# Will this change to a Trainium2 kernel pass its check?

The kernel runs 3 model parts in a row (pe, gru, lumina) on the 8 cores of one Trainium2 chip. It is written with Tile and Bass and kept as a source tree under src/, which a build step joins into one file. The check builds it, runs it in the instruction-level simulator with the race detector on, and compares the outputs with a reference. The source before the change passes.

## The change

~~~diff
--- a/src/common/exchange.py
+++ b/src/common/exchange.py
@@ -2,13 +2,13 @@
 class Exchange:
     def __init__(self, kit):
         self.kit = kit
-    def _send(self, out, src, **pattern):
+    def _send(self, out, src, hold=False, **pattern):
         with self.kit.tc.collective(replica_groups=ALL, shared_outs=[out], sems=1) as cc:
             (arrived,) = cc.sems
             inc = cc.remote_dma_broadcast_einops(out, src, remote_sem=arrived, **pattern)
-            cc.wait_inc(arrived, inc, acquire=[out])
-    def gather(self, out, src, pattern):
-        self._send(out, src, repeat=pattern)
+            cc.wait_inc(arrived, inc, acquire=[out], block_collective=hold)
+    def gather(self, out, src, pattern, hold=False):
+        self._send(out, src, hold, repeat=pattern)
     def scatter(self, out, src, pattern):
         self._send(out, src, rearrange=pattern)
 
--- a/src/common/rank0.py
+++ b/src/common/rank0.py
@@ -2,23 +2,28 @@
 from src.common.names import ALL, BF, CORES, ENG
 def _route(core, rank, node):
     return get_cc_xor_peer_info(core, rank, node_id_4=node)
-def to_rank0(kit, name, src, rows, store, order, engine=ENG.Pool):
-    tc, nc = kit.tc, kit.nc
-    queue = {ENG.Pool: nc.gpsimd, ENG.SP: nc.sync}[engine]
-    parts = nc.dram_tensor(f"{name}_parts", [CORES - 1, *rows], BF)
-    every = parts[tuple(slice(None) for _ in parts.shape)]
-    with tc.collective(replica_groups=ALL, shared_outs=[every], sems=1, stream=name, alternate_barrier_sems=True) as cc:
-        (arrived,) = cc.sems
-        for arm in tc.SwitchCoreId(list(dict.fromkeys([ENG.Pool, engine]))):
-            rank = arm.logical % CORES
-            if rank:
-                to = _route(arm.logical, rank, arm.node_id_4)
-                cc.remote_dma(
-                    every[rank - 1].rearrange(order), src, remote_sem=arrived, pid=to.peer_pid, routing_id=to.peer_routing_id, dma_engine_mask=to.peer_dma_mask
-                )
-            else:
-                masks = [_route(arm.logical ^ r, r, arm.node_id_4).peer_dma_mask for r in range(1, CORES)]
-                cc.wait_entry_barrier(synchronizes=[every])
-                cc.wait_inc(arrived, sum(bin(m).count("1") for m in masks), acquire=[every])
-                store(queue, every)
+class ToRank0:
+    def __init__(self, kit, name, rows, order):
+        self.kit, self.name, self.order = kit, name, order
+        parts = kit.nc.dram_tensor(f"{name}_parts", [CORES - 1, *rows], BF)
+        self.parts = parts[tuple(slice(None) for _ in parts.shape)]
+    def send(self, src):
+        tc = self.kit.tc
+        with tc.collective(replica_groups=ALL, shared_outs=[self.parts], sems=1, stream=self.name, alternate_barrier_sems=True) as cc:
+            (arrived,) = cc.sems
+            for arm in tc.SwitchCoreId([ENG.Pool]):
+                rank = arm.logical % CORES
+                if rank:
+                    to = _route(arm.logical, rank, arm.node_id_4)
+                    out = self.parts[rank - 1].rearrange(self.order)
+                    cc.remote_dma(out, src, remote_sem=arrived, pid=to.peer_pid, routing_id=to.peer_routing_id, dma_engine_mask=to.peer_dma_mask)
+                else:
+                    masks = [_route(arm.logical ^ r, r, arm.node_id_4).peer_dma_mask for r in range(1, CORES)]
+                    cc.wait_entry_barrier(synchronizes=[self.parts])
+                    cc.wait_inc(arrived, sum(bin(m).count("1") for m in masks), acquire=[self.parts])
+    def store(self, engine, write):
+        queue = {ENG.Pool: self.kit.nc.gpsimd, ENG.SP: self.kit.nc.sync}[engine]
+        for arm in self.kit.tc.SwitchCoreId([engine]):
+            if arm.logical % CORES == 0:
+                write(queue, self.parts)
 
--- a/src/gru/outputs.py
+++ b/src/gru/outputs.py
@@ -1,6 +1,6 @@
 from src.common.names import ALU, BF, ENG, F32, P
 from src.common.norms import ColumnNorm
-from src.common.rank0 import to_rank0
+from src.common.rank0 import ToRank0
 from src.gru.config import D, KD, LAST, ROWS, SEQ, STEPS
 from src.gru.drive import tokens
 from src.lumina.config import EPS
@@ -40,13 +40,15 @@
     for k in range(KD):
         turned = L.turn(rows[:ROWS, P * k : P * k + P], gru.yT[:, k, :], after=[mark], mark=k == KD - 1)
     return L.act("copy", out=gru.ytok[:], in_=rows[:ROWS, :D], after=[turned])
-def send(kit):
+def send_and_store(kit):
     gru = kit.gru
     out = kit.outs[1][:, :].rearrange("(t s j) f -> s t j f", s=8, j=SEQ)
     for t in range(STEPS):
         kit.nc.sync.dma_start(out=out[0, t], in_=gru.ytok[SEQ * t : SEQ * t + SEQ, :])
-    def store(queue, parts):
+    def write(queue, parts):
         for t in range(STEPS):
             queue.dma_start(out=out[1:8, t].rearrange("s j f -> j s f"), in_=parts[:, SEQ * t : SEQ * t + SEQ].rearrange("s j f -> j s f"))
-    to_rank0(kit, "gru", gru.ytok[:], [ROWS, D], store, "p f -> p f", ENG.SP)
+    to = ToRank0(kit, "gru", [ROWS, D], "p f -> p f")
+    to.send(gru.ytok[:])
+    to.store(ENG.Pool, write)
 
--- a/src/lumina/back.py
+++ b/src/lumina/back.py
@@ -47,5 +47,5 @@
 def gather(kit):
     lu = kit.lumina
     lu.h2all = kit.arena.tile("lu_h2all", [P, 8, KD * OWN], BF)
-    kit.exchange.gather(lu.h2all[:], lu.h2[:].rearrange("p k t -> p (k t)"), "R p c -> S p R c")
+    kit.exchange.gather(lu.h2all[:], lu.h2[:].rearrange("p k t -> p (k t)"), "R p c -> S p R c", hold=True)
 
--- a/src/lumina/finish.py
+++ b/src/lumina/finish.py
@@ -1,6 +1,6 @@
 from src.common.lanes import Lanes
 from src.common.names import ALU, BF, ENG, F32, P
-from src.common.rank0 import to_rank0
+from src.common.rank0 import ToRank0
 from src.common.warm import warm
 from src.gru.config import SEQ
 from src.lumina.config import D, HALVES, KD, KX, OWN
@@ -18,7 +18,7 @@
         for i in range(HALVES):
             here = slice(KX * i, KX * i + KX)
             bank = psum[:, i, :n]
-            mark = L.group(bank, ((kit.const.ident[:], lu.parts[:, r, n * i : n * i + n]) for r in range(8)))
+            mark = L.group(bank, ((kit.const.ident[:], lu.parts[i][:, r, :]) for r in range(8)))
             src = bank.rearrange("p (k t) -> p k t", k=KX)
             mark = L.dve("tensor_tensor", out=sums[:, here], in0=src, in1=mod(kit, 5)[:, here, None].to_broadcast(half), op=ALU.mult, after=[mark])
             mark = L.dve("tensor_tensor", out=yT[:, here], in0=sums[:, here], in1=lu.x2[:, here], op=ALU.add, after=[mark])
@@ -27,13 +27,15 @@
                 turned = L.turn(rows[:, P * k : P * k + P], yT[:, KX * i + k, :], after=[mark], mark=k == KX - 1)
             out, src = lu.ytok[:, P * KX * i : P * KX * (i + 1)], rows[:, : P * KX]
             L.act("copy", out=out, in_=src, after=[turned]) if i else L.dve("tensor_copy", out=out, in_=src, after=[turned])
-def send(kit):
+def send_and_store(kit):
     ytok = kit.lumina.ytok
     out = kit.outs[2][:, :].rearrange("(t s j) f -> s t j f", s=8, j=SEQ)
     for t in range(OWN // SEQ):
         kit.nc.scalar.dma_start(out=out[0, t], in_=ytok[SEQ * t : SEQ * t + SEQ, :])
-    def store(queue, parts):
+    def write(queue, parts):
         for t in range(OWN // SEQ):
             queue.dma_start(out=out[1:8, t].rearrange("s j f -> j s f"), in_=parts[:, SEQ * t : SEQ * t + SEQ].rearrange("s j f -> j s f"))
-    to_rank0(kit, "lu", ytok[:], [OWN, D], store, "p f -> p f", ENG.SP)
+    to = ToRank0(kit, "lu", [OWN, D], "p f -> p f")
+    to.send(ytok[:])
+    to.store(ENG.SP, write)
 
--- a/src/lumina/front.py
+++ b/src/lumina/front.py
@@ -23,7 +23,7 @@
 def gather(kit):
     lu = kit.lumina
     lu.nall = kit.arena.tile("lu_nall", [P, 8, KX * OWN], BF)
-    kit.exchange.gather(lu.nall[:], kit.gru.n[:].rearrange("p k t -> p (k t)"), "R p c -> S p R c")
+    kit.exchange.gather(lu.nall[:], kit.gru.n[:].rearrange("p k t -> p (k t)"), "R p c -> S p R c", hold=True)
 def run(kit):
     f = Front(kit)
     with f.L.section():
--- a/src/lumina/mlp.py
+++ b/src/lumina/mlp.py
@@ -1,18 +1,31 @@
 from src.common.lanes import Lanes, Ring
 from src.common.names import ACTF, ALU, BF, F32, P
 from src.common.warm import warm
-from src.lumina.config import KD, KF, OWN, T
-def run(kit):
-    arena, lu = kit.arena, kit.lumina
-    L = Lanes(kit, "lumina_mlp")
-    psum = arena.bank("lu_mlp", [P, 8, 512], F32)
-    banks = Ring([psum[:, i] for i in range(7)])
-    hid = arena.tile("lu_hid", [P, KF, T], BF)
-    gates = Ring([t for t in (arena.tile("lu_gate", [P, T], F32, i, 2) for i in range(2))])
-    lu.part = arena.tile("lu_part", [P, 8, KD, OWN], BF)
-    h2 = lu.h2all[:].rearrange("p r (k t) -> p k r t", k=KD)
-    with L.section():
-        warm(L, psum[:, 7], lu.wdown[:, 0, 0:512], 8)
+from src.lumina.config import HALVES, KD, KF, KX, OWN, T
+class Mlp:
+    def __init__(self, kit):
+        arena, lu = kit.arena, kit.lumina
+        self.kit = kit
+        self.hid = arena.tile("lu_hid", [P, KF, T], BF)
+        self.gates = Ring([arena.tile("lu_gate", [P, T], F32, i, 2) for i in range(2)])
+        self.part = [arena.tile("lu_part", [P, 8, KX, OWN], BF, i, HALVES) for i in range(HALVES)]
+        lu.parts = [arena.tile("lu_parts", [P, 8, KX * OWN], BF, i, HALVES) for i in range(HALVES)]
+    def first_half(self):
+        lu = self.kit.lumina
+        L = Lanes(self.kit, "lumina_mlp")
+        psum = self.kit.arena.bank("lu_mlp", [P, 5, 512], F32)
+        banks = Ring([psum[:, i] for i in range(4)])
+        with L.section():
+            warm(L, psum[:, 4], lu.wdown[:, 0, 0:512], 8)
+            self._down(L, banks, 0, self._up(L, banks))
+    def second_half(self):
+        L = Lanes(self.kit, "lumina_mlp2")
+        psum = self.kit.arena.bank("lu_mlp2", [P, 3, 512], F32)
+        with L.section():
+            self._down(L, Ring([psum[:, i] for i in range(3)]), 1, [])
+    def _up(self, L, banks):
+        lu = self.kit.lumina
+        h2 = lu.h2all[:].rearrange("p r (k t) -> p k r t", k=KD)
         made = []
         for m in range(KF):
             at, bank, free = banks.take()
@@ -20,20 +33,24 @@
             for i in range(2):
                 pairs = ((lu.wgu[:, k, i, P * m : P * m + P], h2[:, k]) for k in range(KD))
                 mark = L.group(both[:, i], pairs, after=free)
-            slot, gate, used = gates.take()
+            slot, gate, used = self.gates.take()
             silu = L.act("activation", out=gate[:], in_=bank[:, :T], func=ACTF.Silu, after=[mark, *used])
-            made.append(L.dve("tensor_tensor", out=hid[:, m], in0=gate[:], in1=bank[:, T:], op=ALU.mult, after=[silu]))
-            gates.give(slot, made[-1])
+            made.append(L.dve("tensor_tensor", out=self.hid[:, m], in0=gate[:], in1=bank[:, T:], op=ALU.mult, after=[silu]))
+            self.gates.give(slot, made[-1])
             banks.give(at, made[-1])
-        for m in range(KD):
+        return made
+    def _down(self, L, banks, half, made):
+        lu = self.kit.lumina
+        for m in range(KX):
+            cols = slice(P * (KX * half + m), P * (KX * half + m) + P)
             at, bank, free = banks.take()
             for k in range(KF):
-                mark = L.pe("matmul", bank[:, :T], lhsT=lu.wdown[:, k, P * m : P * m + P], rhs=hid[:, k], start=k == 0, stop=k == KF - 1, after=[made[k], *free], mark=k == KF - 1)
-            out, src = lu.part[:, :, m, :], bank[:, :T].rearrange("p (s t) -> p s t", s=8)
+                after = [*made[k : k + 1], *free]
+                mark = L.pe("matmul", bank[:, :T], lhsT=lu.wdown[:, k, cols], rhs=self.hid[:, k], start=k == 0, stop=k == KF - 1, after=after, mark=k == KF - 1)
+            out, src = self.part[half][:, :, m, :], bank[:, :T].rearrange("p (s t) -> p s t", s=8)
             done = L.dve("tensor_copy", out=out, in_=src, after=[mark]) if m % 2 else L.act("copy", out=out, in_=src, after=[mark])
             banks.give(at, done)
-def scatter(kit):
-    lu = kit.lumina
-    lu.parts = kit.arena.tile("lu_parts", [P, 8, KD * OWN], BF)
-    kit.exchange.scatter(lu.parts[:], lu.part[:].rearrange("p s k t -> p s (k t)"), "R p S c -> S p R c")
+    def scatter(self, half):
+        src = self.part[half][:].rearrange("p s k t -> p s (k t)")
+        self.kit.exchange.scatter(self.kit.lumina.parts[half][:], src, "R p S c -> S p R c")
 
--- a/src/lumina/plan.py
+++ b/src/lumina/plan.py
@@ -66,7 +66,7 @@
     *lay_banks(2, ("lu_modbank", 1, "lu_mod", "lu_mod")),
     *lay_banks(0, ("lu_front", 8, "lu_qkv", "lu_attn")),
     *lay_banks(0, ("lu_back", 4, "lu_oproj", "lu_spread")),
-    *lay_banks(0, ("lu_mlp", 8, "lu_ffn", "lu_ffn")),
+    *lay_banks(0, ("lu_mlp", 5, "lu_ffn", "lu_ffn"), ("lu_mlp2", 3, "lu_ffn", "lu_ffn")),
     *lay_banks(0, ("lu_end", 5, "lu_out", "lu_out")),
 ]
 
--- a/src/pe/finish.py
+++ b/src/pe/finish.py
@@ -1,5 +1,5 @@
 from src.common.names import BF, ENG, P
-from src.common.rank0 import to_rank0
+from src.common.rank0 import ToRank0
 from src.pe.config import D, HALF, SPAN, TILES
 class Rows:
     def __init__(self, L, kit, bank):
@@ -21,9 +21,13 @@
     for t in range(TILES):
         half, at = divmod(t * SPAN, HALF)
         kit.nc.sync.dma_start(out=out[0, t], in_=pe.ytok[at : at + SPAN, half])
-    def store(queue, parts):
+    pe.sent = ToRank0(kit, "pe", [2, HALF, D], "a p f -> p a f")
+    pe.sent.send(pe.ytok[:])
+def store(kit):
+    out = kit.outs[0][:, :].rearrange("(t s j) f -> s t j f", s=8, j=SPAN)
+    def write(queue, parts):
         rows = parts.rearrange("s a (t j) f -> s (a t) j f", j=SPAN)
         for t in range(TILES):
             queue.dma_start(out=out[1:8, t].rearrange("s j f -> j s f"), in_=rows[:, t].rearrange("s j f -> j s f"))
-    to_rank0(kit, "pe", pe.ytok[:], [2, HALF, D], store, "a p f -> p a f", ENG.SP)
+    kit.pe.sent.store(ENG.Pool, write)
 
--- a/src/schedule.py
+++ b/src/schedule.py
@@ -50,13 +50,17 @@
     kit.stream.load(lu_load.late_weights(kit), depth=4)
 def lumina_layer(kit):
     lu_front.gather(kit)
+    pe_finish.store(kit)
     lu_front.run(kit)
-    gru_outputs.send(kit)
     lu_back.swap(kit)
     lu_back.run(kit)
     lu_back.gather(kit)
-    lu_mlp.run(kit)
-    lu_mlp.scatter(kit)
+    gru_outputs.send_and_store(kit)
+    mlp = lu_mlp.Mlp(kit)
+    mlp.first_half()
+    mlp.scatter(0)
+    mlp.second_half()
+    mlp.scatter(1)
     lu_finish.run(kit)
-    lu_finish.send(kit)
+    lu_finish.send_and_store(kit)
 
~~~

## Review

The change splits the lumina MLP into halves, moves stores of gathered rows, and adds block_collective holds. The memory plan of lumina decides whether the halves of lu_part and lu_parts fit. Which offsets and lifetimes does src/lumina/plan.py give to each tile and bank?

~~~text
$ cat -n src/lumina/plan.py | sed -n '1,80p'
1	from src.common.arena import KB
2	from src.common.lay import lay, lay_banks
3	from src.lumina.config import D, DH, FF, HEADS, KD, KF, KX, MOD_TILES, OWN, QKV, T
4	BUFS = [
5	    *lay(54 * KB, ("lu_wmod", KD * MOD_TILES * 128 * 2, "setup", "lu_mod")),
6	    *lay(
7	        86 * KB,
8	        ("lu_wqkv", KD * QKV * 2, "gru_drive", "lu_qkv"),
9	        ("lu_wo", 16 * D * 2, "gru_drive", "lu_oproj"),
10	    ),
11	    *lay(6 * KB, ("lu_wdown", KF * D * 2, "gru_drive", "lu_out")),
12	    *lay(
13	        18 * KB,
14	        ("lu_c0", KX * OWN * 4, "gru_out", "gru_out"),
15	        ("lu_sq0", KX * OWN * 2, "gru_out", "gru_out"),
16	        ("lu_stat0", 2 * OWN * 4, "gru_out", "gru_out"),
17	        ("lu_n0", KX * OWN * 2, "gru_out", "lu_enter"),
18	        ("lu_small", HEADS * 2 * 2 * 4, "lu_qkv", "lu_attn"),
19	        ("lu_yT", KD * OWN * 2, "lu_out", "lu_out"),
20	        ("lu_mix", 8 * 2 * OWN * 2, "lu_qkv", "lu_swap"),
21	    ),
22	    *lay(22 * KB, ("lu_wgu", KD * 2 * FF * 2, "gru_steps", "lu_ffn")),
23	    *lay(
24	        196 * KB,
25	        ("lu_nall", 8 * KX * OWN * 2, "gru_drive", "lu_qkv"),
26	        ("lu_mixr", 8 * 2 * OWN * 2, "gru_drive", "lu_oproj"),
27	        ("lu_h2all", 8 * KD * OWN * 2, "gru_drive", "lu_ffn"),
28	    ),
29	    *lay(
30	        168 * KB,
31	        ("lu_straight", 2 * 2 * 64 * 4, "pe_swap", "lu_qkv"),
32	        ("lu_crossed", 2 * 2 * 64 * 4, "pe_swap", "lu_qkv"),
33	    ),
34	    *lay(170 * KB, ("lu_parts", 8 * KD * OWN * 2, "gru_drive", "lu_out")),
35	    *lay(
36	        49 * KB,
37	        ("lu_hT", KD * T * 2, "lu_enter", "lu_qkv"),
38	        ("lu_square", 2 * 384 * 4, "lu_qkv", "lu_qkv"),
39	        ("lu_unit", 2 * 384 * 4, "lu_qkv", "lu_qkv"),
40	        ("lu_crossed2", 2 * 384 * 4, "lu_qkv", "lu_qkv"),
41	        ("lu_qk", 2 * 384 * 2, "lu_qkv", "lu_qkv"),
42	        ("lu_v", 2 * HEADS * DH * 2, "lu_qkv", "lu_attn"),
43	        ("lu_qkT", 2 * HEADS * T * 2, "lu_qkv", "lu_attn"),
44	        ("lu_p", 3 * 2 * T * 2, "lu_qkv", "lu_attn"),
45	        ("lu_pT", 3 * 2 * T * 2, "lu_qkv", "lu_attn"),
46	    ),
47	    *lay(
48	        176 * KB,
49	        ("lu_hid", KF * T * 2, "lu_ffn", "lu_ffn"),
50	        ("lu_gate", 2 * T * 4, "lu_ffn", "lu_ffn"),
51	        ("lu_part", 8 * KD * OWN * 2, "lu_ffn", "lu_reduce"),
52	        ("lu_ytok", D * 2, "lu_out", "lu_out"),
53	    ),
54	    *lay(
55	        189 * KB + 512,
56	        ("lu_c", KD * OWN * 4, "lu_oproj", "lu_spread"),
57	        ("lu_sq", KD * OWN * 2, "lu_oproj", "lu_spread"),
58	        ("lu_stat", 2 * OWN * 4, "lu_oproj", "lu_spread"),
59	        ("lu_x2", KD * OWN * 4, "lu_oproj", "lu_out"),
60	        ("lu_x2b", KD * OWN * 2, "lu_oproj", "lu_spread"),
61	        ("lu_h2", KD * OWN * 2, "lu_oproj", "lu_spread"),
62	    ),
63	    *lay(189 * KB + 512, ("lu_sums", KD * OWN * 4, "lu_out", "lu_out")),
64	]
65	BANKS = [
66	    *lay_banks(2, ("lu_modbank", 1, "lu_mod", "lu_mod")),
67	    *lay_banks(0, ("lu_front", 8, "lu_qkv", "lu_attn")),
68	    *lay_banks(0, ("lu_back", 4, "lu_oproj", "lu_spread")),
69	    *lay_banks(0, ("lu_mlp", 8, "lu_ffn", "lu_ffn")),
70	    *lay_banks(0, ("lu_end", 5, "lu_out", "lu_out")),
71	]
~~~

plan.py lines 34, 51 and 69 give lu_parts from gru_drive to lu_out at 170 KB, lu_part, and 8 banks for lu_mlp. How does the arena turn an index and count into an address?

~~~text
$ cat -n src/common/arena.py | sed -n '1,58p'
1	from dataclasses import dataclass
2	from src.common.names import BANK, P, nbytes
3	KB = 1024
4	SBUF_BYTES = 206 * KB
5	BANKS = 8
6	@dataclass(frozen=True)
7	class Buf:
8	    name: str
9	    at: int
10	    size: int
11	    first: str
12	    last: str
13	@dataclass(frozen=True)
14	class Bank:
15	    name: str
16	    at: int
17	    count: int
18	    first: str
19	    last: str
20	def _check(rows, stages, limit, start, end):
21	    where = {s: i for i, s in enumerate(stages)}
22	    for r in rows:
23	        assert start(r) >= 0 and end(r) <= limit, f"{r} lies outside the arena"
24	        assert where[r.first] <= where[r.last], f"{r} ends before it starts"
25	    for i, a in enumerate(rows):
26	        for b in rows[i + 1 :]:
27	            bytes_meet = start(a) < end(b) and start(b) < end(a)
28	            live_meet = where[a.first] <= where[b.last] and where[b.first] <= where[a.last]
29	            assert not (bytes_meet and live_meet), f"{a} and {b} live on shared bytes"
30	class Arena:
31	    def __init__(self, sbuf, psum, bufs, banks, stages):
32	        self.sbuf, self.psum = sbuf, psum
33	        _check(bufs, stages, SBUF_BYTES, lambda r: r.at, lambda r: r.at + r.size)
34	        _check(banks, stages, BANKS, lambda r: r.at, lambda r: r.at + r.count)
35	        self.bufs = {r.name: r for r in bufs}
36	        self.banks = {r.name: r for r in banks}
37	        self.placed = {}
38	        assert len(self.bufs) == len(bufs) and len(self.banks) == len(banks), "a name is taken twice"
39	    def tile(self, name, shape, dtype, part=0, parts=1):
40	        row = self.bufs[name]
41	        share = row.size // parts
42	        need = nbytes(dtype)
43	        for n in shape[1:]:
44	            need *= n
45	        assert share % 32 == 0 and need <= share, f"{name}: {need} bytes in {share}"
46	        label = f"{name}_{part}" if parts > 1 else name
47	        return self._place(self.sbuf.tile(list(shape), dtype, name=label, offset=row.at + part * share))
48	    def bank(self, name, shape, dtype, part=0):
49	        row = self.banks[name]
50	        need = nbytes(dtype)
51	        for n in shape[1:]:
52	            need *= n
53	        used = -(-need // BANK)
54	        assert shape[0] <= P and part + used <= row.count, f"{name}: bank {part}+{used} of {row.count}"
55	        return self._place(self.psum.tile(list(shape), dtype, name=f"{name}_{part}", offset=(row.at + part) * BANK))
56	    def _place(self, tile):
57	        self.placed[tile[:].tensor.name] = tile
58	        return tile
~~~

The plan does not show how operations are ordered. What do Lanes, Ring, section and after do in src/common/lanes.py?

~~~text
$ cat -n src/common/lanes.py | sed -n '1,74p'
1	from contextlib import contextmanager
2	ENGINES = ("tensor", "vector", "scalar", "gpsimd")
3	class Lanes:
4	    def __init__(self, kit, name):
5	        self.kit, self.name = kit, name
6	        self.sems = {e: kit.tc.alloc_semaphore(f"{name}_{e}") for e in ENGINES}
7	        self.count = dict.fromkeys(ENGINES, 0)
8	        self.seen = {(a, b): 0 for a in ENGINES for b in ENGINES}
9	        self.last, self.unmarked = {}, {e: set() for e in ENGINES}
10	    @contextmanager
11	    def section(self):
12	        done = {}
13	        with self.kit.tc.tile_critical(name=self.name, done=done):
14	            yield self
15	            for tensor, marks in self.last.items():
16	                for engine, n in marks.items():
17	                    done.setdefault((self.sems[engine], n), []).append(self.kit.arena.placed[tensor][:])
18	            assert not any(self.unmarked.values()), f"unmarked at the end: {self.unmarked}"
19	    def _waits(self, engine, after):
20	        need = {}
21	        for other, n in after:
22	            if n > self.seen[engine, other]:
23	                need[other] = max(n, need.get(other, 0))
24	        for other, n in need.items():
25	            self.seen[engine, other] = n
26	        return list(need.items())
27	    def _emit(self, engine, method, after, mark, operands, args, kwargs):
28	        waits = self._waits(engine, after)
29	        issuer = getattr(self.kit.nc, engine)
30	        attach = 0 if engine == "tensor" else 1
31	        for other, n in waits[attach:]:
32	            issuer.wait_ge(self.sems[other], n)
33	        ins = getattr(issuer, method)(*args, **kwargs)
34	        for other, n in waits[:attach]:
35	            ins.wait_op(self.sems[other], n, "sem-ge")
36	        names = self.unmarked[engine]
37	        names.update(ap.tensor.name for ap in (*args, *kwargs.values(), *operands) if hasattr(ap, "tensor"))
38	        if not mark:
39	            return None
40	        ins.then_inc(self.sems[engine], 1)
41	        self.count[engine] += 1
42	        for name in names:
43	            self.last.setdefault(name, {})[engine] = self.count[engine]
44	        names.clear()
45	        return (engine, self.count[engine])
46	    def pe(self, method, *args, after=(), mark=False, **kwargs):
47	        return self._emit("tensor", method, after, mark, (), args, kwargs)
48	    def dve(self, method, *args, after=(), mark=True, **kwargs):
49	        return self._emit("vector", method, after, mark, (), args, kwargs)
50	    def act(self, method, *args, after=(), mark=True, **kwargs):
51	        return self._emit("scalar", method, after, mark, (), args, kwargs)
52	    def pool(self, method, *args, after=(), mark=True, **kwargs):
53	        after = [*after, ("gpsimd", self.count["gpsimd"])]
54	        return self._emit("gpsimd", method, after, mark, (), args, kwargs)
55	    def group(self, out, pairs, after=(), **kwargs):
56	        pairs = list(pairs)
57	        for i, (lhsT, rhs) in enumerate(pairs):
58	            last = i == len(pairs) - 1
59	            mark = self.pe("matmul", out, lhsT=lhsT, rhs=rhs, start=i == 0, stop=last, after=after if i == 0 else (), mark=last, **kwargs)
60	        return mark
61	    def turn(self, out, in_, after=(), mark=False):
62	        rows, base = in_.shape[0], in_.base_partition()
63	        ident = self.kit.const.ident[base : base + rows, base : base + rows]
64	        return self.pe("transpose", out=out, in_=in_, identity=ident, after=after, mark=mark)
65	class Ring:
66	    def __init__(self, bufs, free=None):
67	        self.bufs = bufs
68	        self.free = free or [[] for _ in bufs]
69	        self.at = -1
70	    def take(self):
71	        self.at = (self.at + 1) % len(self.bufs)
72	        return self.at, self.bufs[self.at], self.free[self.at]
73	    def give(self, at, *marks):
74	        self.free[at] = list(marks)
~~~

Wait semantics are not shown by the kernel source so far. Where do the libraries define or mention block_collective?

~~~text
$ grep -rnE block_collective lib/concourse
(library or docs, not printed)
~~~

The grep pointed to lib/concourse/tile.py lines 734 to 806. What does the code of wait_inc do with the flag and with the slot's semaphore?

~~~text
$ cat -n lib/concourse/tile.py | sed -n '756,835p'
(library or docs, not printed)
~~~

gru_outputs now sends after lu_back.gather, so where is gru.ytok placed, and until which stage?

~~~text
$ cat -n src/gru/plan.py | sed -n '1,31p'
1	from src.common.arena import KB
2	from src.common.lay import lay, lay_banks
3	from src.gru.config import D, GATES, KD, LAST, ROWS, SEQ, STEPS
4	BUFS = [
5	    *lay(
6	        22 * KB,
7	        ("gru_win", KD * 3 * D * 2, "pe_down", "gru_drive"),
8	        ("gru_wback", KD * 3 * D * 2, "pe_down", "gru_steps"),
9	        ("gru_wo", KD * D * 2, "pe_down", "lu_qkv"),
10	    ),
11	    *lay(
12	        153 * KB,
13	        ("gru_rows", 256, "pe_swap", "pe_oproj"),
14	        ("gru_cols", 24 * 4, "pe_swap", "lu_qkv"),
15	        ("gru_h0rows", D * 2, "pe_swap", "pe_oproj"),
16	        ("gru_h0", KD * SEQ * 2, "pe_swap", "gru_steps"),
17	        ("gru_drive", STEPS * 2 * KD * SEQ * 2, "gru_drive", "gru_steps"),
18	        ("gru_drive_n", STEPS * KD * SEQ * 4, "gru_drive", "gru_steps"),
19	        ("gru_states", 2 * KD * SEQ * 4, "gru_drive", "gru_steps"),
20	        ("gru_work", 3 * KD * SEQ * 4, "gru_steps", "gru_steps"),
21	        ("gru_shifted", KD * LAST * 4, "gru_drive", "gru_out"),
22	        ("gru_trail", KD * ROWS * 2, "gru_steps", "lu_qkv"),
23	        ("gru_yT", KD * ROWS * 2, "gru_out", "lu_oproj"),
24	        ("gru_ytok", D * 2, "gru_out", "lu_attn"),
25	    ),
26	]
27	assert GATES * 128 == 3 * D
28	BANKS = [
29	    *lay_banks(3, ("gru_turn", 2, "pe_swap", "pe_swap")),
30	    *lay_banks(0, ("gru_psum", 8, "gru_drive", "gru_out")),
31	]
~~~

The plan sizes depend on constants that are not printed yet. Which values do KD, KX, OWN, T, KF, D and HALVES have?

~~~text
$ cat -n src/lumina/config.py | sed -n '1,26p'
1	from src.common.names import SHARD8
2	T, D, DH = 256, 1536, 64
3	EPS = 1e-6
4	KD = D // 128
5	HEADS = 3
6	HALVES = 2
7	KX = KD // HALVES
8	QKV = 3 * HEADS * DH
9	FF = 512
10	KF = FF // 128
11	OWN = T // 8
12	MODS = 6
13	MOD_TILES = MODS * KD // 8
14	SCALE = 0.125
15	TT = T // 128
16	SPLIT = HEADS * DH // 2
17	SHARDS = {
18	    "lumina_w_q": (None, SHARD8),
19	    "lumina_w_k": (None, SHARD8),
20	    "lumina_w_v": (None, SHARD8),
21	    "lumina_w_gate": (None, SHARD8),
22	    "lumina_w_up": (None, SHARD8),
23	    "lumina_w_down": (SHARD8, None),
24	    "lumina_w_mod": (None, SHARD8),
25	    "lumina_b_mod": (SHARD8,),
26	}
~~~

Lanes showed one set of four semaphores per object and fresh counts, so the reads of lu_hid in the second section rest on tile_critical. Where does tile.py define the section and its done argument, and the semaphore allocation?

~~~text
$ grep -rnE 'def tile_critical|def alloc_semaphore|def SwitchCoreId|def collective\(|def collective_wait_slots|class _?CoreArm|collective_sem.*(ring|count|size)|done: ' lib/concourse/tile.py
(library or docs, not printed)
~~~

gru/plan.py line 24 ends gru_ytok at lu_attn, while the moved send reads it after lu_back.gather. lumina sizes follow from KD 12, OWN 32. Which gru constants set the offset of gru_ytok?

~~~text
$ cat -n src/gru/config.py | sed -n '1,9p'
1	from src.common.names import SHARD8
2	STEPS, SEQ, D = 6, 16, 768
3	KD = D // 128
4	GATES = 3 * KD
5	ROWS = STEPS * SEQ
6	R, Z, N = 0, KD, 2 * KD
7	LAST = 2 * SEQ
8	SHARDS = {"gru_h0": (SHARD8, None)}
9	VECTORS = ("b_in", "b_o")
~~~

The config puts gru_ytok at 156672 plus eleven rows, 168352 to 169888; the lumina rows read start at 172032 or above, or end below 156672. The earlier tile.py grep pointed to SwitchCoreId at line 2623. What does a switch over Pool alone do at its join?

~~~text
$ cat -n lib/concourse/tile.py | sed -n '2623,2700p'
(library or docs, not printed)
~~~

tile.py lines 2645 to 2648 showed that the join levels slots. tile.py did not define tile_critical by name. Do the docs say how a later section waits on done?

~~~text
$ grep -rnE 'done=|tile_critical|block_collective|SwitchCoreId' docs
(library or docs, not printed)
~~~

The grep pointed to programming-models/02-tile.md lines 118 to 160. What do lines 118 to 180 require of a section with done, and of what follows it?

~~~text
$ cat -n docs/trainium-docs/programming-models/02-tile.md | sed -n '118,180p'
(library or docs, not printed)
~~~

02-tile.md lines 147 to 153 showed that, for a section with done, Tile holds each instruction of the body behind prior uses of its tensors, and, where code after the section depends on what the body did with a listed tile, holds that code until the tile's value is reached. Sizes, banks and section orders close on read lines; the Pool stores and the joined slot counts close only in part.

## Verdict

1. The change splits the MLP and its scatter, makes two gather waits block Pool, and separates rank-0 receive and store, moving the pe store and the gru send and store.
2. Memory: gru_ytok, declared only to lu_attn, is now read after lu_back.gather. It lies at 168352 to 169888; the nearest lumina row above starts at 172032, lu_wo ends at 151040. Each lu_parts half needs 8*6*32*2 = 3072 bytes, half its row.
3. Banks: lu_mlp holds 0 to 4, lu_mlp2 5 to 7.
4. lu_hid crosses two sections with fresh lanes. Section one lists its last marks (lanes.py lines 15 to 17), and Tile makes the second body's accesses wait for them. Its ring of three returns each bank with its copy's mark.
5. Blocking waits follow their own send; tile.py lines 770 to 773 name a deadlock with block_collective=True if the wait holds back a later send of its collective that is itself among those counted, or one without which a peer cannot make the counted sends. Each gather block holds one send, ahead of its wait.
6. Rank-0 store: the join levels slots (tile.py lines 2645 to 2648). In the traced order each Pool store comes after the block whose wait_inc acquires the parts it reads.
7. Weighing most, and partly open, are the Pool DMAs, and ring depth, which was not read. They are likely harmless.

Forecast: passes.

## The check

~~~text
tile_stack_pe_gru_lumina.py: 46 modules, 1757 lines
Relative error of output 0 in the simulator: 2.964e-03
Relative error of output 1 in the simulator: 3.948e-03
Relative error of output 2 in the simulator: 4.400e-03
1 passed
~~~

## What the pass rests on

The check passed with all three outputs within 4.4e-3. In the printed diff, _down passes as free the mark of the earlier tile's copy when it takes a bank that an earlier down tile used, now over a ring of only four or three banks for six output tiles. Does the check fail when the matmuls no longer wait for that mark?

The split cuts the MLP ring from seven banks to four and three, so _down takes each of the three lu_mlp2 banks twice for its six output tiles. The mark in free is what makes the matmul that starts a bank again wait until ScalarE or VectorE has copied the previous tile out. Inside a section Tile adds no wait between instructions. Without free, TensorE should overwrite a bank that the copy still reads, with nothing that orders the two accesses.

~~~diff
--- a/src/lumina/mlp.py
+++ b/src/lumina/mlp.py
@@ -45,7 +45,7 @@
             cols = slice(P * (KX * half + m), P * (KX * half + m) + P)
             at, bank, free = banks.take()
             for k in range(KF):
-                after = [*made[k : k + 1], *free]
+                after = [*made[k : k + 1]]
                 mark = L.pe("matmul", bank[:, :T], lhsT=lu.wdown[:, k, cols], rhs=self.hid[:, k], start=k == 0, stop=k == KF - 1, after=after, mark=k == KF - 1)
             out, src = self.part[half][:, :, m, :], bank[:, :T].rearrange("p (s t) -> p s t", s=8)
             done = L.dve("tensor_copy", out=out, in_=src, after=[mark]) if m % 2 else L.act("copy", out=out, in_=src, after=[mark])
~~~

Data race: the simulator's race detector likely raises RaceCondition on a PSUM bank of lu_mlp or lu_mlp2, between a matmul in _down and the copy of the earlier tile in that bank.

~~~text
tile_stack_pe_gru_lumina.py: 46 modules, 1757 lines
E   concourse.bass_interp.WorkerRaceCondition: Worker process crashed during simulation: 1 (exit code 1), 2 (exit code 1), 3 (exit code 1), 4 (exit code 1), 5 (exit code 1), 6 (exit code 1), 7 (exit code 1), 8 (exit code 1)
E   Worker 1 raised bass_rust.PsumBankConflict: PSUM bank conflict (core 0): PE WRITE(lu_mlp_0_6316) and the earlier Activation READ(lu_mlp_0_6316) both use PSUM bank 0, partitions 0-31, and nothing orders them: the earlier instruction is Activation instruction #206 and engine PE is only synchronized with Activation instructions through #205. Two engines may not access one 2048-byte PSUM bank within the same 32-partition quadrant at the same time, reads included and whether or not their bytes overlap (here partitions 0-127 on Activation and 0-127 on PE): the bank is one single-ported RAM per partition and the hardware does not arbitrate. On trn2 the NEFF runs to completion and NRT reports TRAINIUM_NC_ERROR_TYPE_PSUM_COLLISION (NRT_EXEC_COMPLETED_WITH_ERR, code 1004), a colliding read can return corrupted data and a colliding Activation or DVE write is mostly dropped; measured for every pairing of a PE write, an Activation read or write and a DVE read or write in one block, clean across quadrants and across banks. Order the two with a semaphore wait, or put them on different banks. (n
E   Prior Instruction I-6441 : ACT TensorCopy wait:S[lumina_mlp_tensor]>=10 out=[dt.bfloat16@lu_part_0_6312_set:[[1536, 128], [192, 8], [1, 32]]] in=[dt.float32@lu_mlp_0_6316_set:[[2560, 128], [1, 256]]]  update:S[lumina_mlp_scalar]++1 layer=timed_kernel
E   Current Instruction I-6457 :  PE Matmult out=[dt.float32@lu_mlp_0_6316_set:[[2560, 128], [1, 256]]] in=[dt.bfloat16@lu_hid_6309_set:[[1024, 128], [1, 256]], dt.bfloat16@lu_wdown_2448_set+512:[[6144, 128], [1, 128]]] start_tensor_calc=True stop_tensor_calc=False tile_size=(128, 128) tile_position=(0, 0)  layer=timed_kernel
E   Prior READ AP: PhysicalAccessPattern(ap=[[2560, 128], [1, 256]], offset=0, dtype=dt.float32, dynamic_ap_info=None, memref='lu_mlp_0_6316', memsetref='lu_mlp_0_6316_set', shape_register=None, bass_ap=None)
E   Current WRITE AP: PhysicalAccessPattern(ap=[[2560, 128], [1, 256]], offset=0, dtype=dt.float32, dynamic_ap_info=None, memref='lu_mlp_0_6316', memsetref='lu_mlp_0_6316_set', shape_register=None, bass_ap=None)
E   Prior Instruction Traceback:
E     File "test_sim_stack_pe_gru_lumina.py", line 1161, in test_tile_stack_pe_gru_lumina
E       _rtest()
E     File "test_sim_stack_pe_gru_lumina.py", line 867, in test_tile_stack_pe_gru_lumina
E       _ret = tile_stack_pe_gru_lumina_kernel(tc, ins, outs)
E     File "src/main.py:20, in tile_stack_pe_gru_lumina_kernel
E       schedule__run(kit)
E     File "src/schedule.py:22, in schedule__run
E       schedule__lumina_layer(kit)
E     File "src/schedule.py:60, in schedule__lumina_layer
E       mlp.first_half()
E     File "src/lumina/mlp.py:20, in first_half
E       self._down(L, banks, 0, self._up(L, banks))
E     File "src/lumina/mlp.py:51, in _down
E       done = L.dve("tensor_copy", out=out, in_=src, after=[mark]) if m % 2 else L.act("copy", out=out, in_=src, after=[mark])
E     File "src/common/lanes.py:51, in act
E       return self._emit("scalar", method, after, mark, (), args, kwargs)
E     File "src/common/lanes.py:33, in _emit
E       ins = getattr(issuer, method)(*args, **kwargs)
E   Current Instruction Traceback:
E     File "test_sim_stack_pe_gru_lumina.py", line 1161, in test_tile_stack_pe_gru_lumina
E       _rtest()
E     File "test_sim_stack_pe_gru_lumina.py", line 867, in test_tile_stack_pe_gru_lumina
E       _ret = tile_stack_pe_gru_lumina_kernel(tc, ins, outs)
E     File "src/main.py:20, in tile_stack_pe_gru_lumina_kernel
E       schedule__run(kit)
E     File "src/schedule.py:22, in schedule__run
E       schedule__lumina_layer(kit)
E     File "src/schedule.py:60, in schedule__lumina_layer
E       mlp.first_half()
E     File "src/lumina/mlp.py:20, in first_half
E       self._down(L, banks, 0, self._up(L, banks))
E     File "src/lumina/mlp.py:49, in _down
E       mark = L.pe("matmul", bank[:, :lumina_config__T], lhsT=lu.wdown[:, k, cols], rhs=self.hid[:, k], start=k == 0, stop=k == lumina_config__KF - 1, after=after, mark=k == lumina_config__KF - 1)
...
E       return self._emit("tensor", method, after, mark, (), args, kwargs)
E     File "src/common/lanes.py:33, in _emit
E       ins = getattr(issuer, method)(*args, **kwargs)
E   (The other workers' errors are in this exception's `raised`, and on stderr.)
1 failed
~~~

## Why

In src/lumina/mlp.py, _down passes the marks in free to its matmuls. Where a bank last held an earlier down tile, that mark makes TensorE wait for the tile's copy. The changed kernel passed with this wait. Without free, the run failed in first_half with PsumBankConflict: a matmul wrote bank 0 of lu_mlp while nothing ordered it behind ScalarE's copy from that bank into lu_part_0, which increments lumina_mlp_scalar. The runs do not isolate lu_mlp2, the blocking gathers, the split scatter or the moved rank-0 stores.

Where the down matmuls of the lumina MLP took a PSUM bank that an earlier down tile had used, the kernel passed with them waiting for that tile's copy, and the run of the changed kernel without that wait failed.

Read before the verdict: src/lumina/plan.py:1-80, src/common/arena.py:1-58, src/common/lanes.py:1-74, lib/concourse/tile.py:756-835, src/gru/plan.py:1-31, src/lumina/config.py:1-26, src/gru/config.py:1-9, lib/concourse/tile.py:2623-2700, docs/trainium-docs/programming-models/02-tile.md:118-180.
